# Will this change to a Trainium2 kernel pass its check?

The kernel runs 3 model parts in a row (siglip, confl, internlm) on the 8 cores of one Trainium2 chip. It is written with Tile and Bass and kept as a source tree under src/, which a build step joins into one file. The check builds it, runs it in the instruction-level simulator with the race detector on, and compares the outputs with a reference. The source before the change passes.

## The change

~~~diff
--- a/src/internlm/plan.py
+++ b/src/internlm/plan.py
@@ -1,7 +1,7 @@
 KEYS = 43
 W = KEYS + 8
 WO, ICOS, ISIN = range(W + 6, W + 9)
-VALS = (KEYS - 1, W + 11, W + 9, W + 10)
+VALS = (KEYS - 1, W + 9, W + 10, W + 11)
 KB, VB = 16, 32
 def vectors(vec, ins):
     for t in range(2):
--- a/src/prologue.py
+++ b/src/prologue.py
@@ -30,18 +30,18 @@
     nc.sync.wait_ge(s.v_pe, 4)
     iplan.values(nc, a, stream, ins, 0)
     nc.sync.wait_ge(s.vec_pe, 3)
-    for r in range(4):
-        nc.sync.wait_ge(s.gat[r % 2], 16 * (r // 2 + 1))
-        nc.sync.wait_ge(s.up_pe, (1, 6, 11, 15)[r])
-        iplan.keys(nc, a, stream, ins, range(2 * r, 2 * r + 2))
+    nc.sync.wait_ge(s.up_pe, 1)
+    iplan.keys(nc, a, stream, ins, range(6))
     nc.sync.wait_ge(s.gat[1], 48)
+    iplan.keys(nc, a, stream, ins, range(6, 8))
     iplan.weights(nc, a, stream, ins)
     iplan.last(nc, a, stream, ins)
-    iplan.values(nc, a, stream, ins, 2)
-    iplan.values(nc, a, stream, ins, 3)
     nc.sync.wait_ge(s.dn_pe, 40)
     nc.sync.wait_ge(s.conv, 16)
     iplan.values(nc, a, stream, ins, 1)
+    nc.sync.wait_ge(s.gat[0], 80)
+    iplan.values(nc, a, stream, ins, 2)
+    iplan.values(nc, a, stream, ins, 3)
 def columns(nc, a, s, vt, vc):
     vectors.columns(nc, a, vt, a["rowT"], a.f32(4, 15), (s.vec_in3, 16), s.vec_pe)
     vectors.keep(nc, a.f32(4, 15), a["taps"][:, :], (s.vec_pe, 3), s.vec_dve)
~~~

## Review

The diff changes the VALS slots in src/internlm/plan.py and moves waits in the sync stream of src/prologue.py. What does the whole of src/internlm/plan.py do with KEYS, VALS, WO, ICOS and ISIN, and which slots do keys, values, weights and last write?

~~~text
$ cat -n src/internlm/plan.py | sed -n '1,60p'
1	KEYS = 43
2	W = KEYS + 8
3	WO, ICOS, ISIN = range(W + 6, W + 9)
4	VALS = (KEYS - 1, W + 11, W + 9, W + 10)
5	KB, VB = 16, 32
6	def vectors(vec, ins):
7	    for t in range(2):
8	        vec.add(f"ilm_g{t}", ins["internlm_g_a"][1024 * t : 1024 * t + 1024], 8)
9	def keys(nc, a, stream, ins, chunks):
10	    src = ins["internlm_k_past"].rearrange("b k s e -> s (b k) e")
11	    for c in chunks:
12	        stream.load(nc.sync, KEYS + c, a["kTc"][:, KB * c : KB * c + KB, :], src[:, KB * c : KB * c + KB, :])
13	def values(nc, a, stream, ins, c):
14	    src = ins["internlm_v_past"].rearrange("b k s e -> s (b k) e")
15	    stream.load(nc.sync, VALS[c], a[f"v{c}"][:, :, :], src[:, VB * c : VB * c + VB, :])
16	def weights(nc, a, stream, ins):
17	    lo, i = 0, W
18	    for n in ("w_q", "w_k", "w_v"):
19	        w = ins[f"internlm_{n}"]
20	        for t in range(2):
21	            out = a["iw_qkv"][:, 8 * t : 8 * t + 8, lo : lo + w.shape[1]]
22	            stream.load(nc.sync, i, out, w[1024 * t : 1024 * t + 1024, :].rearrange("(p c) n -> p c n", c=8))
23	            i += 1
24	        lo += w.shape[1]
25	def last(nc, a, stream, ins):
26	    stream.load(nc.sync, WO, a["iw_o"][:, :, :], ins["internlm_w_o"].rearrange("(g p) n -> p g n", p=128))
27	    for i, n in ((ICOS, "cos"), (ISIN, "sin")):
28	        stream.load(nc.sync, i, a["ics"][:, i - ICOS, :], ins[f"internlm_{n}"].broadcast_to([128, 64]))
~~~

The file shows W as 51, WO to ISIN as 57 to 59, and VALS moving value chunks 1, 2, 3 from 62, 60, 61 to 60, 61, 62, each passed to stream.load. Which lines of src/ use VALS, the stream's load numbers or the stream's waits?

~~~text
$ grep -rnE 'VALS|KEYS|stream\b|iplan|plan\.(WO|ICOS|ISIN|W|KB|VB)\b' src
src/prologue.py:3:from src.internlm import plan as iplan
src/prologue.py:6:def first(nc, a, s, stream, ins, vs, vc, vt):
src/prologue.py:9:    splan.load(nc, a, stream, ins)
src/prologue.py:11:    nc.sync.wait_ge(*stream.at(splan.WV))
src/prologue.py:12:    splan.load_rest(nc, a, s, stream, ins)
src/prologue.py:14:    cplan.load(nc, a, stream, ins, pid)
src/prologue.py:16:    iplan.vectors(vc, ins)
src/prologue.py:29:def later(nc, a, s, stream, ins):
src/prologue.py:31:    iplan.values(nc, a, stream, ins, 0)
src/prologue.py:36:        iplan.keys(nc, a, stream, ins, range(2 * r, 2 * r + 2))
src/prologue.py:38:    iplan.weights(nc, a, stream, ins)
src/prologue.py:39:    iplan.last(nc, a, stream, ins)
src/prologue.py:40:    iplan.values(nc, a, stream, ins, 2)
src/prologue.py:41:    iplan.values(nc, a, stream, ins, 3)
src/prologue.py:44:    iplan.values(nc, a, stream, ins, 1)
src/schedule.py:6:from src.common.stream import Stream
src/schedule.py:12:from src.internlm import plan as iplan
src/schedule.py:24:def blocks(nc, a, s, stream, vs, vc, vt, full):
src/schedule.py:27:    key = lambda c: keys.chunk(nc, a, s, stream, c, (4, 7))
src/schedule.py:36:    start.run(nc, a, s, stream, S("b_q"), finish)
src/schedule.py:37:    sattn.run(nc, a, s, stream)
src/schedule.py:43:    tables.norms(nc, a, s, stream)
src/schedule.py:48:    sff.up(nc, a, s, stream, 0, up_bias, {0: lambda: schain.settle(nc, a, s, 1), 1: lambda: own.launch(nc, a, s, 1, 0, 288)})
src/schedule.py:50:    tables.expand(nc, a, s, stream, a["taps"])
src/schedule.py:52:    sff.down(nc, a, s, stream, 0, {})
src/schedule.py:53:    sff.up(nc, a, s, stream, 1, up_bias, {2: lambda: take(0), 4: lambda: go(0, 1, 0)})
src/schedule.py:54:    sff.down(nc, a, s, stream, 1, {1: lambda: out(0, 1)})
src/schedule.py:57:    up1 = lambda h, hooks: ff.up(nc, a, s, stream, h, "f1", 10 + 4 * h, 2, C("b_f1up"), cplan.F1UP, hooks)
src/schedule.py:58:    down1 = lambda h, hooks: ff.down(nc, a, s, stream, h, "f1", 10 + 4 * h, (24 + 4 * h, 18 + 4 * h, 6), cplan.F1DOWN, hooks)
src/schedule.py:65:    cqkv.project(nc, a, s, stream, 0, 3, (26, 6), C1, {1: lambda: got(1, 2, 0.5), 2: lambda: go(1, 2, 1)})
src/schedule.py:68:    cqkv.project(nc, a, s, stream, 1, 3, (26, 6), C1)
src/schedule.py:73:    attn.run(nc, a, s, stream, 8, 4, (32, 26, 6))
src/schedule.py:82:    conv.glu(nc, a, s, stream, 0, 4, C1)
src/schedule.py:84:    conv.glu(nc, a, s, stream, 1, 4, C1)
src/schedule.py:87:    iqkv.fold(nc, a, s, stream, C("ilm_g0"), 0)
src/schedule.py:89:    iqkv.fold(nc, a, s, stream, C("ilm_g1"), 1)
src/schedule.py:91:        keys.chunk(nc, a, s, stream, c, (2, 3))
src/schedule.py:95:        conv.project(nc, a, s, stream, h, (40 + 4 * j, 30 + 2 * j, 10 + 2 * j), {})
src/schedule.py:102:    up2 = lambda j, h, hooks: ff.up(nc, a, s, stream, h, "f2", 18 + 4 * j, 5, C("b_f2up"), cplan.F2UP, hooks)
src/schedule.py:103:    down2 = lambda j, h, hooks, later=None: ff.down(nc, a, s, stream, h, "f2", 18 + 4 * j, (48 + 4 * j, 34 + 4 * j, 14), cplan.F2DOWN, hooks, later)
(123 lines in all)
~~~

The plan file shows slots, tiles and the issuing engine, but not the order in which these functions are called. The diff's second hunk is in src/prologue.py. What do the sync stream and the functions round it issue, in which order, and on which semaphores do they wait?

~~~text
$ cat -n src/prologue.py | sed -n '1,80p'
1	from src.common import consts, vectors
2	from src.confl import plan as cplan
3	from src.internlm import plan as iplan
4	from src.siglip import entry, qkv
5	from src.siglip import plan as splan
6	def first(nc, a, s, stream, ins, vs, vc, vt):
7	    splan.vectors(vs, ins)
8	    vectors.load(nc.scalar, vs, a["rowS"], s.vec_in)
9	    splan.load(nc, a, stream, ins)
10	    consts.make(nc, a, s)
11	    nc.sync.wait_ge(*stream.at(splan.WV))
12	    splan.load_rest(nc, a, s, stream, ins)
13	    pid = nc.sync.partition_id()
14	    cplan.load(nc, a, stream, ins, pid)
15	    cplan.vectors(vc, vt, ins, pid)
16	    iplan.vectors(vc, ins)
17	    vectors.load(nc.sync, vt, a["rowT"], s.vec_in3)
18	    vectors.load_columns(nc.sync, vc, a["colC"], s.vec_in2)
19	    nc.tensor.wait_ge(s.con_dve, 1)
20	    ps, loaded = a.f32(7, vs.w), (s.vec_in, 16 * len(vs.loads))
21	    vectors.columns(nc, a, vs, a["rowS"], ps, loaded, s.vec_pe, slice(0, 18))
22	    nc.scalar.wait_ge(s.vec_pe, 1)
23	    nc.scalar.copy(a["biasA"][:, :], ps[:, 0:9])
24	    nc.scalar.copy(a["gainA"][:, :], ps[:, 9:18]).then_inc(s.col_act, 1)
25	    qkv.clear(nc, a, s)
26	    entry.residual_load(nc, a, s, ins, nc.gpsimd.partition_id())
27	    nc.tensor.wait_ge(s.col_act, 1)
28	    vectors.columns(nc, a, vs, a["rowS"], ps, loaded, s.vec_pe, slice(18, None))
29	def later(nc, a, s, stream, ins):
30	    nc.sync.wait_ge(s.v_pe, 4)
31	    iplan.values(nc, a, stream, ins, 0)
32	    nc.sync.wait_ge(s.vec_pe, 3)
33	    for r in range(4):
34	        nc.sync.wait_ge(s.gat[r % 2], 16 * (r // 2 + 1))
35	        nc.sync.wait_ge(s.up_pe, (1, 6, 11, 15)[r])
36	        iplan.keys(nc, a, stream, ins, range(2 * r, 2 * r + 2))
37	    nc.sync.wait_ge(s.gat[1], 48)
38	    iplan.weights(nc, a, stream, ins)
39	    iplan.last(nc, a, stream, ins)
40	    iplan.values(nc, a, stream, ins, 2)
41	    iplan.values(nc, a, stream, ins, 3)
42	    nc.sync.wait_ge(s.dn_pe, 40)
43	    nc.sync.wait_ge(s.conv, 16)
44	    iplan.values(nc, a, stream, ins, 1)
45	def columns(nc, a, s, vt, vc):
46	    vectors.columns(nc, a, vt, a["rowT"], a.f32(4, 15), (s.vec_in3, 16), s.vec_pe)
47	    vectors.keep(nc, a.f32(4, 15), a["taps"][:, :], (s.vec_pe, 3), s.vec_dve)
48	    vectors.keep(nc, a["colC"][:, 0 : vc.w], a["vecC"][:, 0 : vc.w], (s.vec_in2, 16 * len(vc.loads)), s.vec_dve)
49	    for eng in (nc.scalar, nc.vector):
50	        eng.wait_ge(s.vec_dve, 3)
~~~

src/prologue.py shows keys 0 to 7 losing staged waits on gat[0], gat[1] and up_pe 6, 11, 15. The grep names src/schedule.py, where later and the readers are ordered. Where do the gathers, up and down stand there?

~~~text
$ cat -n src/schedule.py | sed -n '20,99p'
20	TAIL = """junk hI it1 it2 rot vN snew qb qI sT im isum iP iPb idiag iPT hall1 ident ident32 ics iw_qkv kTc xown
21	recv0 sel st mv tot nw tmp0 normO gsum y1_0 y1_1"""
22	LAST = "vN idiag iPT v0 v1 v2 v3 mixI iw_o part0 recv0 perm y1_1 sel y2 y2all"
23	LATER = "y2 y2all mixI y1_0 hI it1 it2 rot vN snew qb qI sT im isum iP iPb idiag iPT".split()
24	def blocks(nc, a, s, stream, vs, vc, vt, full):
25	    S, C = (lambda n: a["vecS"][:, vs.col[n] :]), (lambda n: a["vecC"][:, vc.col[n] :])
26	    C1 = lambda n: C(n)[:, 0:1]
27	    key = lambda c: keys.chunk(nc, a, s, stream, c, (4, 7))
28	    got = lambda h, k, factor: chain.collect(nc, a, s, h, k, factor)
29	    take = lambda h: chain.handover(nc, a, s, h, 1, 288)
30	    go = lambda h, k, n: chain.settle(nc, a, s, h, k, n)
31	    out = lambda h, k: own.launch(nc, a, s, h, k, 256)
32	    def finish():
33	        vectors.keep(nc, a.f32(7, vs.w), a["vecS"][:, 0 : vs.w], (s.vec_pe, 2), s.vec_dve)
34	        for eng in (nc.scalar, nc.vector, nc.tensor):
35	            eng.wait_ge(s.vec_dve, 1)
36	    start.run(nc, a, s, stream, S("b_q"), finish)
37	    sattn.run(nc, a, s, stream)
38	    table(nc, a, ACT.Gelu_apprx_tanh, 0)
39	    schain.collect(nc, a, s, 0)
40	    schain.settle(nc, a, s, 0)
41	    own.launch(nc, a, s, 0, 0, 288)
42	    nc.tensor.wait_ge(s.at_x, 4)
43	    tables.norms(nc, a, s, stream)
44	    nc.vector.wait_ge(s.tab_act, 11)
45	    nc.tensor.wait_ge(s.tab_act, 11)
46	    schain.collect(nc, a, s, 1)
47	    up_bias = a["vecS"][:, vs.col["b_up"] : vs.col["b_up"] + 4], S("b_up_t")
48	    sff.up(nc, a, s, stream, 0, up_bias, {0: lambda: schain.settle(nc, a, s, 1), 1: lambda: own.launch(nc, a, s, 1, 0, 288)})
49	    prologue.columns(nc, a, s, vt, vc)
50	    tables.expand(nc, a, s, stream, a["taps"])
51	    cqkv.clear(nc, a, s)
52	    sff.down(nc, a, s, stream, 0, {})
53	    sff.up(nc, a, s, stream, 1, up_bias, {2: lambda: take(0), 4: lambda: go(0, 1, 0)})
54	    sff.down(nc, a, s, stream, 1, {1: lambda: out(0, 1)})
55	    table(nc, a, ACT.Silu, 1)
56	    tables.turn(nc, a, s)
57	    up1 = lambda h, hooks: ff.up(nc, a, s, stream, h, "f1", 10 + 4 * h, 2, C("b_f1up"), cplan.F1UP, hooks)
58	    down1 = lambda h, hooks: ff.down(nc, a, s, stream, h, "f1", 10 + 4 * h, (24 + 4 * h, 18 + 4 * h, 6), cplan.F1DOWN, hooks)
59	    up1(0, {2: lambda: take(1), 3: lambda: go(1, 1, 0)})
60	    down1(0, {0: lambda: out(1, 1)})
61	    nc.tensor.wait_ge(s.tab_dve, 3)
62	    key(0)
63	    up1(1, {1: lambda: got(0, 2, 0.5), 2: lambda: go(0, 2, 1), 3: lambda: own.launch(nc, a, s, 0, 2, 256, False)})
64	    down1(1, {})
65	    cqkv.project(nc, a, s, stream, 0, 3, (26, 6), C1, {1: lambda: got(1, 2, 0.5), 2: lambda: go(1, 2, 1)})
66	    out(1, 2)
67	    cqkv.rotate(nc, a, s, 0)
68	    cqkv.project(nc, a, s, stream, 1, 3, (26, 6), C1)
69	    table(nc, a, ACT.Exp, 2)
70	    cqkv.rotate(nc, a, s, 1)
71	    for h in range(2):
72	        outputs.send(nc, s, full[0], a[f"y0_{h}"][:, :], h, s.yout0)
73	    attn.run(nc, a, s, stream, 8, 4, (32, 26, 6))
74	    table(nc, a, ACT.Sigmoid, 3)
75	    for h in range(2):
76	        got(h, 3, 1.0)
77	        go(h, 3, 2)
78	        out(h, 3)
79	    key(1)
80	    nc.tensor.wait_ge(s.dn_act, 30)
81	    nc.tensor.wait_ge(s.dn_dve, 10)
82	    conv.glu(nc, a, s, stream, 0, 4, C1)
83	    key(2)
84	    conv.glu(nc, a, s, stream, 1, 4, C1)
85	    table(nc, a, ACT.Silu, 4)
86	    nc.tensor.wait_ge(s.kt_act, 6)
87	    iqkv.fold(nc, a, s, stream, C("ilm_g0"), 0)
88	    conv.taps(nc, a, s)
89	    iqkv.fold(nc, a, s, stream, C("ilm_g1"), 1)
90	    for c in (3, 4):
91	        keys.chunk(nc, a, s, stream, c, (2, 3))
92	    conv.norm(nc, a, s, C1)
93	    nc.tensor.wait_ge(s.kt_act, 10)
94	    for j, h in enumerate((1, 0)):
95	        conv.project(nc, a, s, stream, h, (40 + 4 * j, 30 + 2 * j, 10 + 2 * j), {})
96	    nc.tensor.wait_ge(s.cv_dve, 4)
97	    for h in (1, 0):
98	        got(h, 4, 1.0)
99	        go(h, 4, 3)
~~~

The prologue lines do not say where the loaded tiles lie. The diff's tiles are kTc, v0 to v3, iw_qkv, iw_o and ics. Where in src/ are these placed and read?

~~~text
$ grep -rnE 'kTc|iw_qkv|iw_o|"ics"|"v[0-3]"|"v\{|f"v|VALS|\bKEYS\b|ICOS|\bWO\b' src
src/schedule.py:20:TAIL = """junk hI it1 it2 rot vN snew qb qI sT im isum iP iPb idiag iPT hall1 ident ident32 ics iw_qkv kTc xown
src/schedule.py:22:LAST = "vN idiag iPT v0 v1 v2 v3 mixI iw_o part0 recv0 perm y1_1 sel y2 y2all"
src/internlm/mix.py:13:            t.wait_ge(*stream.at(plan.VALS[part]))
src/internlm/mix.py:14:        x = t.matmul(out[:, b, :], a[f"v{part}"][:, c, :], a["iPT"][:, b, :], start=False, stop=b == B - 1, skip_group_check=True)
src/internlm/mix.py:20:    t.wait_ge(*stream.at(plan.WO))
src/internlm/mix.py:24:            x = t.matmul(a.f32(bank), a["mixI"][:, g * 128 : g * 128 + 128], a["iw_o"][:, g, n * 512 : n * 512 + 512], start=g == 0, stop=g == 1)
src/internlm/plan.py:1:KEYS = 43
src/internlm/plan.py:2:W = KEYS + 8
src/internlm/plan.py:3:WO, ICOS, ISIN = range(W + 6, W + 9)
src/internlm/plan.py:4:VALS = (KEYS - 1, W + 11, W + 9, W + 10)
src/internlm/plan.py:12:        stream.load(nc.sync, KEYS + c, a["kTc"][:, KB * c : KB * c + KB, :], src[:, KB * c : KB * c + KB, :])
src/internlm/plan.py:15:    stream.load(nc.sync, VALS[c], a[f"v{c}"][:, :, :], src[:, VB * c : VB * c + VB, :])
src/internlm/plan.py:21:            out = a["iw_qkv"][:, 8 * t : 8 * t + 8, lo : lo + w.shape[1]]
src/internlm/plan.py:26:    stream.load(nc.sync, WO, a["iw_o"][:, :, :], ins["internlm_w_o"].rearrange("(g p) n -> p g n", p=128))
src/internlm/plan.py:27:    for i, n in ((ICOS, "cos"), (ISIN, "sin")):
src/internlm/plan.py:28:        stream.load(nc.sync, i, a["ics"][:, i - ICOS, :], ins[f"internlm_{n}"].broadcast_to([128, 64]))
src/internlm/scores.py:12:        x = t.matmul(out[:, b, :], a["kTc"][:, b, :], a["qI"][:, b, :], start=b == 0, stop=b == B - 1, skip_group_check=True)
src/internlm/qkv.py:13:        w = a["iw_qkv"][:, 8 * t + c, :]
src/internlm/qkv.py:29:        x = t.matmul(a.f32(0), hI[:, c % 8, :], a["iw_qkv"][:, c, :], start=c == 0, stop=c == K - 1)
src/internlm/qkv.py:34:    v.wait_ge(*stream.at(plan.ICOS))
src/internlm/qkv.py:38:    cos, sin = (a["ics"][:, i, :].unsqueeze(1).broadcast_to([128, 3, 64]) for i in range(2))
src/internlm/keys.py:5:    t.wait_ge(*stream.at(plan.KEYS + c))
src/internlm/keys.py:11:            x = t.transpose(ps[:, b * 128 : b * 128 + 128], a["kTc"][:, GROUP * n + b, :], a["ident"][:, :])
src/internlm/keys.py:14:        nc.scalar.copy(a["kTc"][:, GROUP * n : GROUP * n + GROUP, :].rearrange("p b s -> p (b s)"), ps).then_inc(s.kt_act, 1)
src/common/plan.py:46:    yield chain(94464, 102656, ("v0", BF, 128, 32, 128))
src/common/plan.py:47:    yield chain(102656, 110848, ("iw_o", BF, 128, 2, 2048))
src/common/plan.py:48:    yield chain(112096, 128480, ("v2", BF, 128, 32, 128), ("v3", BF, 128, 32, 128))
src/common/plan.py:51:    yield chain(128480, 144864, ("iw_qkv", BF, 128, 16, 512))
src/common/plan.py:52:    yield chain(144864, 153056, ("v1", BF, 128, 32, 128))
src/common/plan.py:53:    yield chain(175584, SLAB, ("kTc", BF, 128, 128, 128), ("ics", BF, 128, 2, 64))
src/confl/attn.py:17:    mlp.down(nc, a, s, h, pieces, D, lhs, [128], a["cw_o"], [(s.at_x, outs + 2 * h + 2)], stream.at(plan.WO), True, {})
src/confl/plan.py:2:(F1UP, F1DOWN, WQ, WK, WV, WO, COS, SIN, B_F1, B_O, PW1U, PW1G, PW2, B_PW2, F2UP, F2DOWN, B_F2, NORMS) = range(15, 33)
src/confl/plan.py:24:    put(WO, a["cw_o"][:, :, :], rows(g("w_o"), 1))
src/siglip/attn.py:29:    mlp.down(nc, a, s, h, (6 * h, 3 * h, 3 * h), D, lhs, [128, 128], a["sw_o"], ready, stream.at(plan.WO), True, {})
src/siglip/plan.py:2:X0, X1, X2, X3, WQ, WK, WV, WO, UP, DOWN, DOWN_T, BO, BD, GM, BM = range(15)
src/siglip/plan.py:24:    put(WO, a["sw_o"][0:DH, :, :], g("w_o").rearrange("(h p) n -> p h n", p=DH))
~~~

The grep shows kTc at 175584 and v0, v2, v3, v1 at fixed offsets in src/common/plan.py lines 46 to 53, but not what else lies there. src/schedule.py does show key(0) at line 62, after both siglip halves. Which tiles share those offsets?

~~~text
$ cat -n src/common/plan.py | sed -n '1,75p'
1	from concourse import mybir
2	BF, F = mybir.dt.bfloat16, mybir.dt.float32
3	SLAB = 208896
4	def chain(o, end, *items):
5	    out = {}
6	    for name, dtype, *shape in items:
7	        n = 4 if dtype == F else 2
8	        for s in shape[1:]:
9	            n *= s
10	        out[name] = (o, shape, dtype)
11	        o += -(-n // 32) * 32
12	    assert o <= end, (items[0][0], o, end)
13	    return out
14	def constants():
15	    yield chain(0, 2176, ("ident", BF, 128, 128), ("sel", BF, 128, 2, 32), ("gsum", F, 128, 128), ("selg", BF, 4, 128),
16	                ("perm", BF, 128, 128), ("fold", F, 128, 32), ("ident32", F, 128, 128), ("junk", F, 128, 8))
17	    yield chain(2176, 11072, ("biasA", BF, 128, 9), ("gainA", F, 128, 9), ("colC", BF, 128, 96), ("vecS", F, 128, 64),
18	                ("vecC", F, 128, 96), ("taps", F, 128, 15), ("brow", BF, 4, 8, 288), ("qkvb", F, 128, 6), ("biasL", BF, 128, 4, 256))
19	def owner():
20	    both = lambda name, dtype, n: ((name + "0", dtype, 128, n), (name + "1", dtype, 128, n))
21	    yield chain(11072, 22528, ("xown", F, 128, 2, 288), *both("xn", BF, 288), *both("tmp", F, 288), ("normO", BF, 128, 2, 256),
22	                *both("hsend", BF, 288), ("st", F, 128, 2, 6), ("mv", F, 128, 2, 2), ("tot", F, 128, 2, 4), ("nw", F, 128, 2, 2, 4),
23	                *both("y0_", BF, 288), *both("y1_", BF, 256), ("y2", BF, 128, 256))
24	def exchange():
25	    both = lambda name, *shape: ((name + "0", BF, *shape), (name + "1", BF, *shape))
26	    yield chain(22528, 55296, *both("hall", 128, 8, 288), *both("part", 128, 2, 1152), *both("recv", 128, 2, 1152), *both("hid", 128, 5, 256))
27	    yield chain(22528, 50176, ("h1", BF, 128, 9, 512), ("xnat", BF, 128, 4, 1152), ("xn1_0", BF, 128, 1152), ("xn1_1", BF, 128, 1152),
28	                ("st1", F, 128, 4, 3, 6), ("mv1", F, 128, 4, 2), ("nx1", F, 128, 2, 2), ("nw1", F, 128, 2, 2, 2), ("x64", BF, 64, 1152))
29	    yield chain(50176, 55296, ("y2all", BF, 128, 8, 256))
30	def scratch():
31	    yield chain(55296, 67776, ("qT", BF, 128, 2, 512), ("kT", BF, 128, 2, 512), ("V", BF, 128, 4, 144), ("P", BF, 128, 3, 512),
32	                ("PT", BF, 128, 2, 512), ("mixT", BF, 128, 2, 512), ("sm", F, 128, 4, 4))
33	    yield chain(55296, 67776, ("rowS", BF, 1, 5632))
34	    yield chain(67776, 86272, ("cs", BF, 128, 2, 4, 32), ("cexp", BF, 128, 8, 128), ("cosT", BF, 128, 512), ("sinT", BF, 128, 512),
35	                ("swap", BF, 128, 128), ("diag", BF, 128, 15, 128), ("uT", BF, 128, 526), ("qraw", BF, 128, 512), ("kraw", BF, 128, 512),
36	                ("vraw", BF, 128, 2, 256), ("rt", F, 128, 2, 256), ("sig", F, 128, 2, 256), ("cst", F, 128, 4, 6), ("cmv", F, 128, 4, 2),
37	                ("csq", F, 128, 2, 4), ("ctot", F, 128, 2, 4), ("cstall", F, 128, 8, 8), ("cn", BF, 128, 4, 128))
38	    yield chain(68288, 70336, ("inverse", BF, 128, 3, 128))
39	    yield chain(77536, 86272, ("rowL", BF, 4, 10, 256))
40	    yield chain(67776, 86272, ("hI", BF, 128, 8, 128), ("it1", F, 128, 384), ("it2", F, 128, 384), ("rot", F, 128, 384), ("vN", BF, 128, 128),
41	                ("snew", F, 128, 2), ("qb", BF, 128, 256), ("qI", BF, 128, 128, 2), ("sT", F, 128, 256), ("im", F, 128, 4), ("isum", F, 128, 8),
42	                ("iP", F, 128, 2, 128), ("iPb", BF, 128, 2, 128), ("idiag", BF, 128, 2, 128), ("iPT", BF, 128, 128, 2), ("mixI", BF, 128, 256))
43	def weights():
44	    yield chain(86272, 94464, ("normS", BF, 128, 4, 288), ("normL", BF, 128, 8, 256))
45	    yield chain(94880, 128480, ("sw_qkv", BF, 128, 3, 9, 144), ("sw_o", BF, 128, 2, 1152), ("sw_up", BF, 128, 9, 538), ("sw_down", BF, 128, 5, 1152))
46	    yield chain(94464, 102656, ("v0", BF, 128, 32, 128))
47	    yield chain(102656, 110848, ("iw_o", BF, 128, 2, 2048))
48	    yield chain(112096, 128480, ("v2", BF, 128, 32, 128), ("v3", BF, 128, 32, 128))
49	    yield chain(128480, 175584, ("cw_f1up", BF, 128, 8, 512), ("cw_f1down", BF, 128, 4, 1024), ("cw_qkv", BF, 128, 3, 8, 128), ("cw_o", BF, 128, 1, 1024),
50	                ("cw_pw1", BF, 128, 2, 8, 128), ("cw_pw2", BF, 128, 1, 1024), ("cw_f2up", BF, 128, 8, 512), ("cw_f2down", BF, 128, 4, 1024))
51	    yield chain(128480, 144864, ("iw_qkv", BF, 128, 16, 512))
52	    yield chain(144864, 153056, ("v1", BF, 128, 32, 128))
53	    yield chain(175584, SLAB, ("kTc", BF, 128, 128, 128), ("ics", BF, 128, 2, 64))
54	    yield chain(191968, 208352, ("rowT", BF, 1, 1920), ("sg_qkv", BF, 128, 3, 9, 144))
55	def tables():
56	    for part in (constants, owner, exchange, scratch, weights):
57	        yield from part()
~~~

The earlier lines do not say how stream.load numbers its semaphores, or who increments gat, conv, up_pe and dn_pe. Which lines of src/ define Stream and touch these semaphores?

~~~text
$ grep -rnE 'class Stream|def (load|at|gather)\b|s\.gat\b|gat\[|s\.conv\b|s\.up_pe|s\.dn_pe|s\.v_pe|"(gat|conv|up_pe|dn_pe|v_pe)"' src
src/prologue.py:30:    nc.sync.wait_ge(s.v_pe, 4)
src/prologue.py:34:        nc.sync.wait_ge(s.gat[r % 2], 16 * (r // 2 + 1))
src/prologue.py:35:        nc.sync.wait_ge(s.up_pe, (1, 6, 11, 15)[r])
src/prologue.py:37:    nc.sync.wait_ge(s.gat[1], 48)
src/prologue.py:42:    nc.sync.wait_ge(s.dn_pe, 40)
src/prologue.py:43:    nc.sync.wait_ge(s.conv, 16)
src/schedule.py:117:    nc.gpsimd.wait_ge(s.gat[1], 96)
src/schedule.py:147:        for sem, n in ((s.gat[1], 96), (s.y_dve, 3), (s.yout0, 16 * 8), (s.il_dve, 1), (s.dn_act, 42), (s.dn_dve, 14), (s.up_act, 26)):
src/internlm/spread.py:29:    exchange.gather(nc, s, a["hall1"][:, :, 0:256], a["hsend1"][:, 0:256], s.gat[1])
src/internlm/qkv.py:18:    v.wait_ge(s.gat[1], ARRIVE * arrived)
src/internlm/qkv.py:19:    nc.scalar.wait_ge(s.gat[1], ARRIVE * arrived)
src/common/stream.py:2:class Stream:
src/common/stream.py:5:    def at(self, i):
src/common/stream.py:7:    def load(self, eng, i, out, in_):
src/common/mlp.py:7:    t.wait_ge(s.gat[h], ARRIVE * arrived)
src/common/mlp.py:15:        i.then_inc(s.up_pe, 1)
src/common/mlp.py:16:        nc.scalar.wait_ge(s.up_pe, n + m + 1)
src/common/mlp.py:34:        i.then_inc(s.dn_pe, 1)
src/common/mlp.py:36:        eng.wait_ge(s.dn_pe, n[0] + q + 1)
src/common/vectors.py:24:def load(eng, vec, row, sem):
src/common/own.py:52:    exchange.gather(nc, s, a[f"hall{h}"][:, :, 0:W], a[f"hsend{h}"][:, 0:W], s.gat[h])
src/common/own.py:54:        nc.gpsimd.wait_ge(s.gat[h], ARRIVE * (k + 1))
src/common/exchange.py:2:def gather(nc, s, out, src, sem):
src/common/sems.py:9:REMOTE = ["gat0", "gat1", "sct00", "sct01", "sct10", "sct11", "conv", "yout0", "yout1", "last", "free"]
src/confl/plan.py:16:def load(nc, a, stream, ins, pid):
src/confl/conv.py:14:    t.wait_ge(s.gat[h], ARRIVE * arrived)
src/confl/conv.py:42:    exchange.gather(nc, s, a["cstall"][:, :, :], mv[:, :, :].rearrange("p t z -> p (t z)"), s.conv)
src/confl/conv.py:45:    v.wait_ge(s.conv, ARRIVE)
src/confl/qkv.py:12:    t.wait_ge(s.gat[h], ARRIVE * arrived)
src/build.py:158:def load(name):
src/siglip/attn.py:12:    nc.gpsimd.wait_ge(s.v_pe, 4)
src/siglip/plan.py:13:def load(nc, a, stream, ins):
src/siglip/qkv.py:69:        x.then_inc(s.v_pe, 1)
src/siglip/qkv.py:71:        eng.wait_ge(s.v_pe, u + 1)
~~~

src/common/plan.py puts kTc over rowT and sg_qkv from 191968, and the grep shows gat incremented through exchange.gather in own.py line 52 and spread.py line 29. Where in the rest of src/schedule.py are the fifth gather on gat[0] and the value readers?

~~~text
$ cat -n src/schedule.py | sed -n '97,165p'
97	    for h in (1, 0):
98	        got(h, 4, 1.0)
99	        go(h, 4, 3)
100	        out(h, 4)
101	        key(6 - h)
102	    up2 = lambda j, h, hooks: ff.up(nc, a, s, stream, h, "f2", 18 + 4 * j, 5, C("b_f2up"), cplan.F2UP, hooks)
103	    down2 = lambda j, h, hooks, later=None: ff.down(nc, a, s, stream, h, "f2", 18 + 4 * j, (48 + 4 * j, 34 + 4 * j, 14), cplan.F2DOWN, hooks, later)
104	    up2(0, 1, {})
105	    down2(0, 1, {})
106	    up2(1, 0, {3: lambda: got(1, 5, 0.5)})
107	    def last_norm():
108	        own.average(nc, a, s, 1, 5)
109	        chain.final(nc, a, s, 1, 5)
110	        spread.square(nc, a, s)
111	    def last_spread():
112	        spread.average(nc, a, s, 11)
113	        spread.normalize(nc, a, s)
114	    rest = []
115	    down2(1, 0, {0: last_norm, 2: last_spread}, rest)
116	    spread.launch(nc, a, s)
117	    nc.gpsimd.wait_ge(s.gat[1], 96)
118	    for send in rest:
119	        send()
120	    key(7)
121	    warm(nc, a, 7, 0)
122	def tail(nc, a, s, stream, full):
123	    got = lambda: chain.collect(nc, a, s, 0, 5, 0.5)
124	    outputs.send(nc, s, full[1], a["y1_1"][:, :], 1, s.yout1)
125	    iqkv.project(nc, a, s, 6, got)
126	    table(nc, a, ACT.Exp, 5)
127	    own.average(nc, a, s, 0, 5)
128	    iqkv.rotate(nc, a, s, stream)
129	    chain.final(nc, a, s, 0, 5)
130	    nc.gpsimd.wait_ge(s.y_dve, 4)
131	    outputs.send(nc, s, full[1], a["y1_0"][:, :], 0, s.yout1)
132	    scores.cached(nc, a, s)
133	    scores.softmax(nc, a, s)
134	def run(tc, ins, outs):
135	    nc = tc.nc
136	    ins = {n: t[(slice(None),) * len(t.shape)] for n, t in ins.items()}
137	    a = Arena(nc, plan.SLAB)
138	    for table in plan.tables():
139	        a.place(table)
140	    s, stream = Sems(tc), Stream(tc)
141	    vs, vc, vt = vectors.Vectors(), vectors.Columns(), vectors.Vectors()
142	    full = [nc.dram_tensor(f"full{i}", list(o.shape), BF) for i, o in enumerate(outs[0:2])]
143	    with tc.tile_critical(name="blocks", done={(s.fin, 1): a.listed(None, range(8), LATER) + [full[0][:, :]]}):
144	        prologue.first(nc, a, s, stream, ins, vs, vc, vt)
145	        prologue.later(nc, a, s, stream, ins)
146	        blocks(nc, a, s, stream, vs, vc, vt, full)
147	        for sem, n in ((s.gat[1], 96), (s.y_dve, 3), (s.yout0, 16 * 8), (s.il_dve, 1), (s.dn_act, 42), (s.dn_dve, 14), (s.up_act, 26)):
148	            nc.sync.wait_ge(sem, n)
149	        for load in range(iplan.ISIN, iplan.ISIN + 4):
150	            nc.sync.wait_ge(*stream.at(load))
151	        nc.sync.nop().then_inc(s.fin, 1)
152	    outputs.store(nc.sync, outs[0], full[0])
153	    with tc.tile_critical(name="tail", done={(s.fin1, 1): a.listed(TAIL, (0, 1, 2, 3, 4, 5)) + [full[1][:, :]]}):
154	        tail(nc, a, s, stream, full)
155	        for sem, n in ((s.il_dve, 7), (s.yout1, 16 * 8)):
156	            nc.sync.wait_ge(sem, n)
157	        nc.sync.nop().then_inc(s.fin1, 1)
158	    outputs.store(nc.sync, outs[1], full[1])
159	    with tc.tile_critical(name="last", done={(s.fin2, 1): a.listed(LAST, (0, 1, 2, 3, 5, 6))}):
160	        mix.values(nc, a, s, stream)
161	        mix.project(nc, a, s, stream)
162	        mix.collect(nc, a, s, 7)
163	        outputs.send_blocks(nc, s, a["y2all"][:, :, :], a["y2"][:, :], s.last)
164	        nc.gpsimd.wait_ge(s.sent, 16 * (1 + 24 + 12 + 16 + 1 + 1))
165	        nc.gpsimd.wait_ge(s.last, 16)
~~~

The grep located Stream at src/common/stream.py line 2, with at on line 5 and load on line 7; its lines were not shown. How does a load number choose its semaphore and count, and does load itself wait?

~~~text
$ cat -n src/common/stream.py | sed -n '1,20p'
1	RING = 16
2	class Stream:
3	    def __init__(self, tc):
4	        self.ring = [tc.alloc_semaphore(f"load{i}") for i in range(RING)]
5	    def at(self, i):
6	        return self.ring[i % RING], 16 * (i // RING + 1)
7	    def load(self, eng, i, out, in_):
8	        if i >= RING:
9	            eng.wait_ge(self.ring[i % RING], 16 * (i // RING))
10	        eng.dma_start(out=out, in_=in_).then_inc(self.ring[i % RING], 16)
~~~

The earlier grep showed mix.py line 13 waiting on stream.at(plan.VALS[part]) and line 14 reading the value tile. In which order does mix take the four parts, and under which condition does it wait?

~~~text
$ cat -n src/internlm/mix.py | sed -n '1,35p'
1	from src.common import exchange
2	from src.common.exchange import ARRIVE
3	from src.internlm import plan
4	from src.internlm.config import B
5	def values(nc, a, s, stream):
6	    t, ps = nc.tensor, a.f32(5, 256)
7	    out = ps.rearrange("p (g b) -> p b g", g=2)
8	    t.matmul(ps, a["vN"][:, :], a["idiag"][:, :, :].rearrange("p g b -> p (g b)"), start=True, stop=False, skip_group_check=True)
9	    t.wait_ge(s.il_dve, 7)
10	    for b in range(B):
11	        part, c = divmod(b, plan.VB)
12	        if c == 0:
13	            t.wait_ge(*stream.at(plan.VALS[part]))
14	        x = t.matmul(out[:, b, :], a[f"v{part}"][:, c, :], a["iPT"][:, b, :], start=False, stop=b == B - 1, skip_group_check=True)
15	    x.then_inc(s.il_pe, 1)
16	    nc.vector.wait_ge(s.il_pe, 7)
17	    nc.vector.tensor_copy(a["mixI"][:, :], ps).then_inc(s.il_dve, 1)
18	def project(nc, a, s, stream):
19	    t, part = nc.tensor, flat(a["part0"])
20	    t.wait_ge(*stream.at(plan.WO))
21	    t.wait_ge(s.il_dve, 8)
22	    for n, bank in enumerate((0, 1, 2, 3)):
23	        for g in range(2):
24	            x = t.matmul(a.f32(bank), a["mixI"][:, g * 128 : g * 128 + 128], a["iw_o"][:, g, n * 512 : n * 512 + 512], start=g == 0, stop=g == 1)
25	        x.then_inc(s.il_pe, 1)
26	        eng, sem = ((nc.scalar, s.il_act), (nc.vector, s.il_dve))[n % 2]
27	        eng.wait_ge(s.il_pe, 8 + n)
28	        (eng.tensor_copy if n % 2 else eng.copy)(part[:, n * 512 : n * 512 + 512], a.f32(bank)).then_inc(sem, 1)
29	    nc.gpsimd.wait_ge(s.il_act, 5)
30	    nc.gpsimd.wait_ge(s.il_dve, 10)
31	    exchange.scatter(nc, s, flat(a["recv0"]).unsqueeze(1), part.unsqueeze(1), s.sct[0][0])
32	def flat(t):
33	    return t.rearrange("p u f -> p (u f)")[:, 0:2048]
34	def collect(nc, a, s, arrived):
35	    t, ps, recv = nc.tensor, a.f32(6, 256), flat(a["recv0"])
~~~

stream.py loads from number 16 on wait for the number 16 earlier; mix.py waits per part, in part order, inside the last block, after out(0, 4) on schedule.py line 100. Which lines use rowT or sg_qkv under key chunks 4 and 5, which others run on sync behind the new gat[0] wait, and what is ARRIVE?

~~~text
$ grep -rnE 'sg_qkv|rowT|nc\.sync|\.sync\.|ARRIVE =' src
src/prologue.py:11:    nc.sync.wait_ge(*stream.at(splan.WV))
src/prologue.py:13:    pid = nc.sync.partition_id()
src/prologue.py:17:    vectors.load(nc.sync, vt, a["rowT"], s.vec_in3)
src/prologue.py:18:    vectors.load_columns(nc.sync, vc, a["colC"], s.vec_in2)
src/prologue.py:30:    nc.sync.wait_ge(s.v_pe, 4)
src/prologue.py:32:    nc.sync.wait_ge(s.vec_pe, 3)
src/prologue.py:34:        nc.sync.wait_ge(s.gat[r % 2], 16 * (r // 2 + 1))
src/prologue.py:35:        nc.sync.wait_ge(s.up_pe, (1, 6, 11, 15)[r])
src/prologue.py:37:    nc.sync.wait_ge(s.gat[1], 48)
src/prologue.py:42:    nc.sync.wait_ge(s.dn_pe, 40)
src/prologue.py:43:    nc.sync.wait_ge(s.conv, 16)
src/prologue.py:46:    vectors.columns(nc, a, vt, a["rowT"], a.f32(4, 15), (s.vec_in3, 16), s.vec_pe)
src/schedule.py:148:            nc.sync.wait_ge(sem, n)
src/schedule.py:150:            nc.sync.wait_ge(*stream.at(load))
src/schedule.py:151:        nc.sync.nop().then_inc(s.fin, 1)
src/schedule.py:152:    outputs.store(nc.sync, outs[0], full[0])
src/schedule.py:156:            nc.sync.wait_ge(sem, n)
src/schedule.py:157:        nc.sync.nop().then_inc(s.fin1, 1)
src/schedule.py:158:    outputs.store(nc.sync, outs[1], full[1])
src/schedule.py:167:    nc.sync.dma_start(out=outs[2][:, :], in_=a["y2all"][:, :, :].rearrange("p q w -> p (q w)"))
src/internlm/plan.py:12:        stream.load(nc.sync, KEYS + c, a["kTc"][:, KB * c : KB * c + KB, :], src[:, KB * c : KB * c + KB, :])
src/internlm/plan.py:15:    stream.load(nc.sync, VALS[c], a[f"v{c}"][:, :, :], src[:, VB * c : VB * c + VB, :])
src/internlm/plan.py:22:            stream.load(nc.sync, i, out, w[1024 * t : 1024 * t + 1024, :].rearrange("(p c) n -> p c n", c=8))
src/internlm/plan.py:26:    stream.load(nc.sync, WO, a["iw_o"][:, :, :], ins["internlm_w_o"].rearrange("(g p) n -> p g n", p=128))
src/internlm/plan.py:28:        stream.load(nc.sync, i, a["ics"][:, i - ICOS, :], ins[f"internlm_{n}"].broadcast_to([128, 64]))
src/common/plan.py:54:    yield chain(191968, 208352, ("rowT", BF, 1, 1920), ("sg_qkv", BF, 128, 3, 9, 144))
src/common/exchange.py:1:ARRIVE = 16
src/confl/plan.py:18:    put = lambda i, out, in_: stream.load(nc.sync, i, out, in_)
src/siglip/plan.py:17:        stream.load(nc.sync, X0 + t, a["xnat"][:, t, :], x[:, t, :])
src/siglip/plan.py:19:        stream.load(nc.sync, WQ + i, a["sw_qkv"][:, i, :, :], rows(g(n), 9))
src/siglip/plan.py:22:    put = lambda i, out, in_: stream.load(nc.sync, i, out, in_)
src/siglip/plan.py:23:    nc.sync.wait_ge(s.zero, 1)
src/siglip/qkv.py:26:    nc.vector.tensor_tensor(a["sg_qkv"][:, i, :, :], a["sw_qkv"][:, i, :, :], gain, ALU.mult).then_inc(s.fold_w, 1)
src/siglip/qkv.py:31:        x = nc.scalar.activation(a["sg_qkv"][:, 1, c, :], a["sw_qkv"][:, 1, c, :], ACT.Copy, scale=a["gainA"][:, c : c + 1])
src/siglip/qkv.py:37:    t, h1, w = nc.tensor, a["h1"], a["sg_qkv"]
src/siglip/qkv.py:62:    t, h1, w = nc.tensor, a["h1"], a["sg_qkv"]
~~~

The last grep shows ARRIVE 16, sg_qkv read by nc.tensor in siglip/qkv.py, rowT used by vectors.columns, and no sync work in blocks before schedule.py line 148. Does own.launch, at own.py line 52, gather once per launch and after its own waits, so that half 0 reaches 80?

~~~text
$ cat -n src/common/own.py | sed -n '1,60p'
1	from concourse import mybir
2	from src.common import exchange
3	from src.common.exchange import ARRIVE
4	from src.common.rsqrt import rsqrt
5	ALU = mybir.AluOpType
6	BANK = 5
7	def total(nc, a, s, h, k, W):
8	    t, ps, recv, sel = nc.tensor, a.f32(BANK + h, W), a[f"recv{h}"], a["sel"]
9	    t.wait_ge(s.own_dve[h], 2 * k)
10	    for u in range(2):
11	        t.wait_ge(s.sct[h][u], ARRIVE * (k + 1))
12	        for g in range(4):
13	            i = t.matmul(ps[32 * g : 32 * g + 32, :], sel[:, u, :], recv[:, u, g * W : g * W + W], start=u == 0, stop=u == 1, skip_group_check=True)
14	    i.then_inc(s.own_pe[h], 1)
15	def prepare(nc, a, h, bias, factor=1.0):
16	    x = a["xown"][:, h, 0 : bias.shape[1]]
17	    nc.vector.scalar_tensor_tensor(x, bias, factor, x, ALU.mult, ALU.add)
18	def update(nc, a, s, h, k, W, factor=1.0):
19	    v, x = nc.vector, a["xown"][:, h, 0:W]
20	    v.drain()
21	    v.wait_ge(s.own_pe[h], 2 * k + 1)
22	    v.scalar_tensor_tensor(x, a.f32(BANK + h, W), factor, x, ALU.mult, ALU.add)
23	    v.drain()
24	    rows(nc, a, s, h, W)
25	def rows(nc, a, s, h, W):
26	    v, st, mv = nc.vector, a["st"][:, h, :], a["mv"][:, h, :]
27	    v.bn_stats(st, a["xown"][:, h, 0:W])
28	    v.drain()
29	    v.bn_aggr(mv, st)
30	    v.drain()
31	    v.scalar_tensor_tensor(mv[:, 1:2], mv[:, 0:1], mv[:, 0:1], mv[:, 1:2], ALU.mult, ALU.add).then_inc(s.own_dve[h], 1)
32	def average(nc, a, s, h, k):
33	    nc.tensor.wait_ge(s.own_dve[h], 2 * k + 1)
34	    nc.tensor.matmul(a.f32(BANK + h, 2), a["gsum"][:, :], a["mv"][:, h, :], start=True, stop=True).then_inc(s.own_pe[h], 1)
35	def moments(nc, a, s, h, k, eps):
36	    v, ps, tot = nc.vector, a.f32(BANK + h, 2), a["tot"][:, h, :]
37	    v.wait_ge(s.own_pe[h], 2 * k + 2)
38	    v.tensor_scalar(tot[:, 1:2], ps[:, 1:2], eps, None, ALU.add)
39	    v.drain()
40	    v.scalar_tensor_tensor(tot[:, 2:3], ps[:, 0:1], ps[:, 0:1], tot[:, 1:2], ALU.mult, ALU.subtract)
41	    return ps[:, 0:1], rsqrt(v, tot[:, 2:3], a["nw"][:, h, :, 0:1])
42	def normalize(nc, a, s, h, k, W, eps, gain, bias):
43	    v, xn, tmp, K = nc.vector, a[f"xn{h}"][:, 0:W], a[f"tmp{h}"][:, 0:W], W // 32
44	    mean, r = moments(nc, a, s, h, k, eps)
45	    v.scalar_tensor_tensor(tmp, a["xown"][:, h, 0:W], mean, gain, ALU.subtract, ALU.mult)
46	    v.drain()
47	    v.scalar_tensor_tensor(xn, tmp, r, bias, ALU.mult, ALU.add)
48	    v.drain()
49	    v.transpose(a[f"hsend{h}"][:, 0:W].rearrange("p (c t) -> p c t", c=K), xn.rearrange("p (q c) -> p c q", c=K)).then_inc(s.own_dve[h], 1)
50	def launch(nc, a, s, h, k, W, hold=True):
51	    nc.gpsimd.wait_ge(s.own_dve[h], 2 * k + 2)
52	    exchange.gather(nc, s, a[f"hall{h}"][:, :, 0:W], a[f"hsend{h}"][:, 0:W], s.gat[h])
53	    if hold:
54	        nc.gpsimd.wait_ge(s.gat[h], ARRIVE * (k + 1))
~~~

own.py lines 50 to 54 show one gather per launch and a wait for ARRIVE * (k + 1), so launch(0, 4) takes gat[0] to 16 * 5 = 80. Those lines show the gather issued after an own_dve wait on gpsimd and no wait on sync. Not opened: exchange.gather, vectors.columns and the body of siglip/qkv.py. Does the changed kernel pass the check?

## Verdict

1. The change drops the staged gat waits before key chunks 0 to 5 of kTc and up_pe 6 and 11 before chunks 2 to 5, puts chunks 6 and 7 behind gat[1] 48, loads v1 before v2 and v3, and adds a gat[0] 80 wait.
2. Memory: each key chunk is 16 * 128 * 2 = 4096 bytes, so chunk 4 begins at 191968, and chunks 4 to 6 lie over rowT and sg_qkv (plan.py 53, 54). Before, up_pe 11 and gat waits also held them. Now v_pe 4, vec_pe 3 and up_pe 1 remain before chunks 4 and 5, and chunk 6 also waits for gat[1] 48. sg_qkv's readers are on nc.tensor, and sff.up (schedule.py 48) follows start.run (36). vec_pe 3 belongs to the rowT columns (prologue.py 46, 47); that its increment follows the last read is likely, not read.
3. v1 keeps dn_pe 40 and conv 16. v2, v3, iw_qkv and iw_o stay behind gat[1] 48.
4. Ring: loads wait for number i - 16 (stream.py 8, 9). The new VALS 60, 61, 62 match issue order 1, 2, 3, and mix.py 13 uses the same table. Schedule.py 149 still covers 59 to 62.
5. The weightiest risk is deadlock at gat[0] 80. Half 0 launches k 0 to 4 (schedule.py 41, 54, 63, 78, 100), each gathering once (own.py 52). No sync work in blocks precedes line 148, and v2 and v3 are read in the last block. It is reachable. Remote arrival order inside exchange.gather was not read; likely sound.

Forecast: passes.

## The check

~~~text
tile_stack_siglip_confl_internlm.py: 41 modules, 1414 lines
Relative error of output 0 in the simulator: 3.649e-03
Relative error of output 1 in the simulator: 4.975e-03
Relative error of output 2 in the simulator: 6.442e-03
1 passed
~~~

## What the pass rests on

The changed kernel passed, which does not show why. Chunk 4 of kTc starts at 191968 on rowT, and up_pe 11 no longer precedes it, so vec_pe 3 at prologue.py line 32 matters more. Where does vectors.columns read rowT, wait for vec_in3 and increment vec_pe?

~~~text
$ cat -n src/common/vectors.py | sed -n '1,60p'
1	class Vectors:
2	    def __init__(self):
3	        self.n, self.w, self.col, self.loads, self.cuts = 0, 0, {}, [], []
4	    def add(self, name, ap, k=1, blocks=1):
5	        n = ap.shape[0]
6	        self.col[name] = self.w
7	        self.loads.append((self.n, n, ap))
8	        for b in range(blocks):
9	            m = n // blocks
10	            for c in range(k):
11	                self.cuts.append((self.w, self.n + b * m + c, m // k, k))
12	                self.w += 1
13	        self.n += n
14	class Columns:
15	    def __init__(self):
16	        self.w, self.col, self.loads = 0, {}, []
17	    def add(self, name, ap, k=1):
18	        self.col[name] = self.w
19	        self.loads.append((self.w, k, ap))
20	        self.w += k
21	def load_columns(eng, vec, tile, sem):
22	    for lo, k, ap in vec.loads:
23	        eng.dma_start(out=tile[:, lo : lo + k], in_=ap.rearrange("(p k) -> p k", k=k)).then_inc(sem, 16)
24	def load(eng, vec, row, sem):
25	    for lo, n, ap in vec.loads:
26	        eng.dma_start(out=row[:, lo : lo + n], in_=ap.rearrange("(r n) -> r n", r=1)).then_inc(sem, 16)
27	def columns(nc, a, vec, row, ps, loaded, sem, part=slice(None)):
28	    t, one = nc.tensor, a["ident"][0:1, 0:1]
29	    if not part.start:
30	        t.matmul(ps, a["ident"][:, :], a["sel"][:, 0, 16:17].broadcast_to([128, vec.w]), start=True, stop=True, skip_group_check=True)
31	    t.wait_ge(*loaded)
32	    for w, lo, n, k in vec.cuts[part]:
33	        x = t.matmul(ps[0:n, w : w + 1], row[:, lo : lo + (n - 1) * k + 1 : k], one, start=True, stop=True, skip_group_check=True)
34	    x.then_inc(sem, 1)
35	def keep(nc, ps, out, ready, sem):
36	    nc.vector.wait_ge(*ready)
37	    nc.vector.tensor_copy(out, ps).then_inc(sem, 1)
38	def spread(nc, a, banks, rows, out, loaded, pe, act):
39	    t, n, W = nc.tensor, rows.shape[1], rows.shape[2]
40	    per = 512 // W
41	    for load in loaded:
42	        t.wait_ge(*load)
43	    for j in range(0, n, per):
44	        ps, k = a.f32(banks[j // per]), min(per, n - j)
45	        if j // per > 1 or (j and banks[0] == banks[1]):
46	            t.wait_ge(act[0], act[1] + j // per - (banks[0] != banks[1]))
47	        for i in range(k):
48	            x = t.matmul(ps[:, i * W : i * W + W], a["selg"][:, :], rows[:, j + i, :], start=True, stop=True, skip_group_check=True)
49	        x.then_inc(pe[0], 1)
50	        nc.scalar.wait_ge(pe[0], pe[1] + j // per + 1)
51	        nc.scalar.copy(out[:, j : j + k, :], ps[:, 0 : k * W].rearrange("p (i w) -> p i w", i=k)).then_inc(act[0], 1)
~~~

The prologue and schedule lines place prologue.columns after sff.up of half 0, and the earlier grep put the up_pe increment at mlp.py line 15. How many increments does one up call make, and does the first come before rowT is read on the tensor engine?

~~~text
$ cat -n src/common/mlp.py | sed -n '1,40p'
1	from concourse import mybir
2	from src.common import exchange, tokens
3	from src.common.exchange import ARRIVE
4	ACT = mybir.ActivationFunctionType
5	def up(nc, a, s, h, n, K, w, sizes, func, bias, arrived, loaded, hooks):
6	    t, hall, hid = nc.tensor, a[f"hall{h}"], a[f"hid{h}"]
7	    t.wait_ge(s.gat[h], ARRIVE * arrived)
8	    t.wait_ge(*loaded)
9	    for m, rows in enumerate(sizes):
10	        ps = a.f32((n + m) % 2, 256)
11	        if n + m > 1:
12	            t.wait_ge(s.up_act, n + m - 1)
13	        for c in range(K):
14	            i = t.matmul(ps[0:rows, :], w(c, m), tokens.half(hall, c), start=c == 0, stop=c == K - 1)
15	        i.then_inc(s.up_pe, 1)
16	        nc.scalar.wait_ge(s.up_pe, n + m + 1)
17	        nc.scalar.activation(hid[0:rows, m, :], ps[0:rows, :], func, bias=bias(m)[0:rows, 0:1]).then_inc(s.up_act, 1)
18	        hooks.get(m, lambda: None)()
19	def pieces(D):
20	    return [(u, lo, min(512, D - lo)) for u in range(2) for lo in range(0, D, 512)]
21	def down(nc, a, s, h, n, D, lhs, sizes, w, ready, loaded, both, hooks, later=None):
22	    t, part, count = nc.tensor, a[f"part{h}"], len(pieces(D)) // 2
23	    t.wait_ge(*loaded)
24	    t.wait_ge(s.dn_act, n[1])
25	    t.wait_ge(s.dn_dve, n[2])
26	    for q, (u, lo, cols) in enumerate(pieces(D)):
27	        ps, dve = a.f32(2 + q % 2, cols), both and q % 2
28	        if q > 1:
29	            t.wait_ge(*((s.dn_dve, n[2] + q // 2) if dve else (s.dn_act, n[1] + (q // 2 if both else q - 1))))
30	        for m, rows in enumerate(sizes):
31	            if q == 0 or (u == 1 and lo == 0):
32	                t.wait_ge(*ready[m] if q == 0 else ready[-1])
33	            i = t.matmul(ps, lhs(m, u), w[0:rows, m, lo : lo + cols], start=m == 0, stop=m == len(sizes) - 1)
34	        i.then_inc(s.dn_pe, 1)
35	        eng = nc.vector if dve else nc.scalar
36	        eng.wait_ge(s.dn_pe, n[0] + q + 1)
37	        out = part[:, u, lo : lo + cols]
38	        (eng.tensor_copy(out, ps) if dve else eng.copy(out, ps)).then_inc(s.dn_dve if dve else s.dn_act, 1)
39	        hooks.get(q, lambda: None)()
40	        if q % count == count - 1:
~~~

The lines read so far did not show who else waits on vec_in3, the semaphore given to the rowT load, or on vec_pe. Which lines of src/ mention vec_in3, vec_pe or vec_dve?

~~~text
$ grep -rnE 'vec_in3|vec_pe|vec_dve' src
src/prologue.py:17:    vectors.load(nc.sync, vt, a["rowT"], s.vec_in3)
src/prologue.py:21:    vectors.columns(nc, a, vs, a["rowS"], ps, loaded, s.vec_pe, slice(0, 18))
src/prologue.py:22:    nc.scalar.wait_ge(s.vec_pe, 1)
src/prologue.py:28:    vectors.columns(nc, a, vs, a["rowS"], ps, loaded, s.vec_pe, slice(18, None))
src/prologue.py:32:    nc.sync.wait_ge(s.vec_pe, 3)
src/prologue.py:46:    vectors.columns(nc, a, vt, a["rowT"], a.f32(4, 15), (s.vec_in3, 16), s.vec_pe)
src/prologue.py:47:    vectors.keep(nc, a.f32(4, 15), a["taps"][:, :], (s.vec_pe, 3), s.vec_dve)
src/prologue.py:48:    vectors.keep(nc, a["colC"][:, 0 : vc.w], a["vecC"][:, 0 : vc.w], (s.vec_in2, 16 * len(vc.loads)), s.vec_dve)
src/prologue.py:50:        eng.wait_ge(s.vec_dve, 3)
src/schedule.py:33:        vectors.keep(nc, a.f32(7, vs.w), a["vecS"][:, 0 : vs.w], (s.vec_pe, 2), s.vec_dve)
src/schedule.py:35:            eng.wait_ge(s.vec_dve, 1)
src/common/sems.py:3:vec_in2 vec_in3 n1_dve n1_pe n1_evd n1_act qk_pe qk_dve qk_act v_pe
src/common/sems.py:4:v_act v_dve res_pe res_act vec_in cst_dve vec_pe vec_dve rot_pe rot_dve
src/siglip/qkv.py:8:    nc.gpsimd.wait_ge(s.vec_pe, 2)
~~~

The earlier lines were printed before the change was applied. Does the changed later in src/prologue.py hold the vec_pe wait just before up_pe 1?

~~~text
$ cat -n src/prologue.py | sed -n '28,52p'
28	    vectors.columns(nc, a, vs, a["rowS"], ps, loaded, s.vec_pe, slice(18, None))
29	def later(nc, a, s, stream, ins):
30	    nc.sync.wait_ge(s.v_pe, 4)
31	    iplan.values(nc, a, stream, ins, 0)
32	    nc.sync.wait_ge(s.vec_pe, 3)
33	    nc.sync.wait_ge(s.up_pe, 1)
34	    iplan.keys(nc, a, stream, ins, range(6))
35	    nc.sync.wait_ge(s.gat[1], 48)
36	    iplan.keys(nc, a, stream, ins, range(6, 8))
37	    iplan.weights(nc, a, stream, ins)
38	    iplan.last(nc, a, stream, ins)
39	    nc.sync.wait_ge(s.dn_pe, 40)
40	    nc.sync.wait_ge(s.conv, 16)
41	    iplan.values(nc, a, stream, ins, 1)
42	    nc.sync.wait_ge(s.gat[0], 80)
43	    iplan.values(nc, a, stream, ins, 2)
44	    iplan.values(nc, a, stream, ins, 3)
45	def columns(nc, a, s, vt, vc):
46	    vectors.columns(nc, a, vt, a["rowT"], a.f32(4, 15), (s.vec_in3, 16), s.vec_pe)
47	    vectors.keep(nc, a.f32(4, 15), a["taps"][:, :], (s.vec_pe, 3), s.vec_dve)
48	    vectors.keep(nc, a["colC"][:, 0 : vc.w], a["vecC"][:, 0 : vc.w], (s.vec_in2, 16 * len(vc.loads)), s.vec_dve)
49	    for eng in (nc.scalar, nc.vector):
50	        eng.wait_ge(s.vec_dve, 3)
~~~

prologue.py line 32 stands just before up_pe 1. mlp.py line 15 increments once per piece, inside sff.up, whose call for half 0 comes before prologue.columns; vectors.py lines 31 to 34 wait for vec_in3, read rowT, then increment vec_pe. The grep names no sync wait on vec_in3. Without line 32, does key chunk 4 collide with rowT, and which check reports it?

The wait for vec_pe 3 guards rowT at 191968, where key chunk 4 of kTc begins. up_pe 1 comes from the first piece of sff.up for half 0, before the rowT matmuls of prologue.columns, and the change removed up_pe 11, which came after them. Without vec_pe 3, sync issues the load of chunk 4 ordered neither after the rowT load, whose vec_in3 the tensor engine awaits, nor after the rowT matmuls. The kernel should fail with a data race on those bytes.

~~~diff
--- a/src/prologue.py
+++ b/src/prologue.py
@@ -29,7 +29,6 @@
 def later(nc, a, s, stream, ins):
     nc.sync.wait_ge(s.v_pe, 4)
     iplan.values(nc, a, stream, ins, 0)
-    nc.sync.wait_ge(s.vec_pe, 3)
     nc.sync.wait_ge(s.up_pe, 1)
     iplan.keys(nc, a, stream, ins, range(6))
     nc.sync.wait_ge(s.gat[1], 48)
~~~

Data race: the build should succeed, and the race detector should raise RaceCondition in the run, between the kTc load of key chunk 4 and either the rowT load or a tensor-engine read of rowT.

~~~text
tile_stack_siglip_confl_internlm.py: 41 modules, 1413 lines
E   concourse.bass_interp.WorkerRaceCondition: Worker process crashed during simulation: 1 (exit code 1), 2 (exit code 1), 3 (exit code 1), 4 (exit code 1), 5 (exit code 1), 6 (exit code 1), 7 (exit code 1), 8 (exit code 1)
E   Worker 1 raised bass_rust.RaceCondition: Single-core race (core 0)
E   WRITE(timed_kernel/kTc_210) without proper synchronization with prior op READ(timed_kernel/rowT_212) which is PE instruction #420, but this WRITE is only synchronized with PE instructions through #381. The current op is SDMA packets on HWDGE queue of SP (qSPDynamicHW) engines 0,1,2,3,4,5,6,7,8,9,10,11,12,13,14,15 (#59 on engine 0).
E   Prior Instruction I-1309 :  PE Matmult wait:S[vec_in3]>=16 out=[dt.float32@bank4_set:[[512, 128], [1, 1]]] in=[dt.bfloat16@timed_kernel/ident_94_set:[[128, 1], [1, 1]], dt.bfloat16@timed_kernel/rowT_212_set:[[1920, 1], [1, 128]]] start_tensor_calc=True stop_tensor_calc=True tile_size=(32, 128) tile_position=(0, 0)  layer=timed_kernel
E   Current Instruction I-385 :  SP DMACopy wait:S[load15]>=32 out=[dt.bfloat16@timed_kernel/kTc_210_set+8192:[[16384, 128], [128, 16], [1, 128]]] in=[dt.bfloat16@internlm_k_past_set+1048576:[[128, 128], [16384, 16], [1, 128]]] queue=qSPDynamicHW mode=Copy oob_is_err=True cce_op=AluOpType.bypass single_packet=False ant_dge_precooked=True  update:S[load15]+=16 layer=timed_kernel
E   Prior READ AP: PhysicalAccessPattern(ap=[[1920, 1], [1, 128]], offset=0, dtype=dt.bfloat16, dynamic_ap_info=None, memref='timed_kernel/rowT_212', memsetref='timed_kernel/rowT_212_set', shape_register=None, bass_ap=None)
E   Current WRITE AP: PhysicalAccessPattern(ap=[[16384, 128], [128, 16], [1, 128]], offset=8192, dtype=dt.bfloat16, dynamic_ap_info=None, memref='timed_kernel/kTc_210', memsetref='timed_kernel/kTc_210_set', shape_register=None, bass_ap=None)
E   Shadow view of prior READ:831
E   Shadow view of current WRITE:955
E   Prior Instruction Traceback:
E     File "test_sim_stack_siglip_confl_internlm.py", line 1161, in test_tile_stack_siglip_confl_internlm
E       _rtest()
E     File "test_sim_stack_siglip_confl_internlm.py", line 867, in test_tile_stack_siglip_confl_internlm
E       _ret = tile_stack_siglip_confl_internlm_kernel(tc, ins, outs)
E     File "src/main.py:6, in tile_stack_siglip_confl_internlm_kernel
E       schedule__run(tc, ins, outs)
E     File "src/schedule.py:146, in schedule__run
E       schedule__blocks(nc, a, s, stream, vs, vc, vt, full)
E     File "src/schedule.py:49, in schedule__blocks
E       prologue__columns(nc, a, s, vt, vc)
E     File "src/prologue.py:45, in prologue__columns
E       common_vectors__columns(nc, a, vt, a["rowT"], a.f32(4, 15), (s.vec_in3, 16), s.vec_pe)
E     File "src/common/vectors.py:33, in common_vectors__columns
E       x = t.matmul(ps[0:n, w : w + 1], row[:, lo : lo + (n - 1) * k + 1 : k], one, start=True, stop=True, skip_group_check=True)
E   Current Instruction Traceback:
E     File "test_sim_stack_siglip_confl_internlm.py", line 1161, in test_tile_stack_siglip_confl_internlm
E       _rtest()
E     File "test_sim_stack_siglip_confl_internlm.py", line 867, in test_tile_stack_siglip_confl_internlm
E       _ret = tile_stack_siglip_confl_internlm_kernel(tc, ins, outs)
E     File "src/main.py:6, in tile_stack_siglip_confl_internlm_kernel
E       schedule__run(tc, ins, outs)
E     File "src/schedule.py:145, in schedule__run
E       prologue__later(nc, a, s, stream, ins)
E     File "src/prologue.py:33, in prologue__later
E       internlm_plan__keys(nc, a, stream, ins, range(6))
E     File "src/internlm/plan.py:12, in internlm_plan__keys
E       stream.load(nc.sync, internlm_plan__KEYS + c, a["kTc"][:, internlm_plan__KB * c : internlm_plan__KB * c + internlm_plan__KB, :], src[:, internlm_plan__KB * c : internlm_plan__KB * c + internlm_plan__KB, :])
E     File "src/common/stream.py:10, in load
E       eng.dma_start(out=out, in_=in_).then_inc(self.ring[i % common_stream__RING], 16)
E   caused by RuntimeError: in instruction I-385: OpDebugInfo(OpDebugInfoData { op_name: None, tensorizer_id: None, filename: Some("tile_stack_siglip_confl_internlm.py"), lineno: Some(60), bass_funcname: Some("common_stream__Stream.load"), kernel_name: Some("test_tile_stack_siglip_confl_internlm:timed_kernel"), 
E   (The other workers' errors are in this exception's `raised`, and on stderr.)
1 failed
~~~

## Why

In src/common/plan.py, kTc chunk 4 begins at 191968, the offset of rowT. The change drops up_pe 6 and 11 from sync ahead of that chunk's load, but vec_pe 3 still stands before it in src/prologue.py, and vectors.columns increments vec_pe after its rowT matmuls. With that wait removed from the changed kernel, the run raised RaceCondition: the kTc write was synchronized with PE only through instruction #381, while the rowT read was #420. The runs do not isolate the dropped gat waits, the overlap with sg_qkv, the new gat[0] 80 wait, the renumbered VALS or the v1, v2, v3 order. In these runs, the key load over rowT held where sync awaited vec_pe 3 first, and raced where, in the changed order, that wait was taken away and up_pe 1 stayed.

Read before the verdict: src/internlm/plan.py:1-60, src/prologue.py:1-80, src/schedule.py:20-99, src/common/plan.py:1-75, src/schedule.py:97-165, src/common/stream.py:1-20, src/internlm/mix.py:1-35, src/common/own.py:1-60.
